# Will this change to a Trainium2 kernel pass its check?

The kernel runs 3 model parts in a row (persimmon, moonl, qwen317) on the 8 cores of one Trainium2 chip. It is written with Tile and Bass and kept as a source tree under src/, which a build step joins into one file. The check builds it, runs it in the instruction-level simulator with the race detector on, and compares the outputs with a reference. The source before the change passes.

## The change

~~~diff
--- a/src/ending.py
+++ b/src/ending.py
@@ -20,47 +20,50 @@
                 x.stack_rows(m.recv5[:, :WIDTH], out[112:128, :WIDTH])
             x.scatter(getattr(m, f"recv{t}")[:, :WIDTH], out[:, :WIDTH])
     with job.section():
-        normed = middle.norm_rows(job, 1, sum_banks)
+        normed = middle.norm_rows(job, middle.sum_rows(job, 1, sum_banks))
         for i, fill in enumerate(left):
             fill(m.banks[2 + i % 2])
         own = middle.flip(job, 1, normed, m.banks[4:6])
         middle.split_tokens(job, normed)
+        qwen317_plan.load_weights(job, [projected])
     x.gather(m.group1[:], own[:])
-    pages = persimmon_tail.pages(job)
-    x.to_first(pages)
     job.act.preload_act_table_set("silu_and_others")
     with job.section():
-        gate_up.blocks(0, range(2))
-        normed = middle.norm_rows(job, 2, sum_banks)
-        gated = gate_up.blocks(0, range(2, HIDDEN_BLOCKS))
+        gate_up.blocks(0, range(3))
+        normed = middle.norm_rows(job, middle.sum_rows(job, 2, sum_banks))
+        gated = gate_up.blocks(0, range(3, HIDDEN_BLOCKS))
         job.result([m.group0], [gated])
         own = middle.flip(job, 2, normed, m.banks[4:6])
         enter.selections(job)
         prepare.tables(job)
     x.gather(m.group2[:], own[:])
     x.stack_rows(m.splits[:].rearrange("p j n -> p (j n)"), m.split_rows[16:32].rearrange("p j n -> p (j n)"))
+    pages = persimmon_tail.pages(job)
+    x.to_first(pages[:2])
     with job.tc.If(job.rank < 1):
-        x.store(job.outs[0], pages, range(len(pages)))
+        x.store(job.outs[0], pages[:2], range(2))
     with job.section():
         gated = gate_up.blocks(1, range(HIDDEN_BLOCKS))
         job.result([m.group1], [gated])
-    with job.section():
-        qwen317_plan.load_weights(job, [projected])
     down(4, 0, 1)
     with job.section():
         gate_up.blocks(2, range(2))
+        copies = enter.pick(job, m.recv5, m.splits, banks)
+    x.to_first(pages[2:])
+    with job.section():
         prepare.clear(job, [attended])
-        copies = enter.pick(job, m.recv5, m.splits, banks)
         gate_up.blocks(2, range(2, 3))
         enter.flip(job, copies, flip_bank)
         gated = gate_up.blocks(2, range(3, HIDDEN_BLOCKS))
         job.result([m.group2], [gated])
         enter.measure(job, copies)
-        project.project(job, m.banks[5])
+        read = project.project(job, m.banks[5])
         qwen317_plan.load_values(job, [gated])
-        finish.clear(job, [gated])
+    with job.tc.If(job.rank < 1):
+        x.store(job.outs[0], pages[2:], range(2, 6))
     down(2, 3)
     with job.section():
+        finish.clear(job, [read])
         scored = attend.scores(job, m.banks[6], flip_bank)
         softened = attend.soften(job, m.banks[6], scored)
         tail.rows_out(job, 1, m.ring(5, 7))
--- a/src/moonl/enter.py
+++ b/src/moonl/enter.py
@@ -5,14 +5,19 @@
 from src.common.tables import column
 from src.moonl.config import BLOCKS, EPS, LATENT, LATENT_BLOCKS, WIDTH, rows
 Op, Act = mybir.AluOpType, mybir.ActivationFunctionType
-def norm(job, part, src, wait, normed):
+def measure(job, part, src, wait, normed):
     room, src, out = job.mem.room3, src[part, :], normed[part, :]
     job.touch(normed, room)
     hold(job.act, *wait, job.normed2_read)
     squared = job.A.tick(job.act.activation(out, src, Act.Square, accum_out=room[part, 0:1]))
-    scaled = inverse_root(job, room[part, 1:2], room[part, 0:1], 1.0 / WIDTH, EPS, squared, part.start)
-    hold(job.dve, scaled)
-    return job.V.tick(job.dve.tensor_scalar(out, src, room[part, 1:2], None, Op.mult))
+    return inverse_root(job, room[part, 1:2], room[part, 0:1], 1.0 / WIDTH, EPS, squared, part.start)
+def scale(job, part, src, measured, normed):
+    job.touch(normed, job.mem.room3)
+    hold(job.dve, measured)
+    scales = job.mem.room3[part, 1:2]
+    return job.V.tick(job.dve.tensor_scalar(normed[part, :], src[part, :], scales, None, Op.mult))
+def norm(job, part, src, wait, normed):
+    return scale(job, part, src, measure(job, part, src, wait, normed), normed)
 def flip(job, half, normed, ready, gain, banks):
     m, n = job.mem, rows(half)
     out = getattr(m, f"own{half}")
--- a/src/moonl/middle.py
+++ b/src/moonl/middle.py
@@ -3,13 +3,13 @@
 from src.common.fold import fold
 from src.common.order import hold
 from src.common.tables import column
+from src.moonl import enter
 from src.moonl.config import BLOCKS, WIDTH
-from src.moonl.enter import norm
 Op, Act = mybir.AluOpType, mybir.ActivationFunctionType
 PIECES = (((0, (0, 1), slice(0, 32)),), ((1, (1,), slice(0, 32)),), ((1, (0,), slice(0, 16)), (0, (2,), slice(32, 48))))
 FLIPPED = ((32, slice(None)), (32, slice(1, 2)), (48, slice(0, 3, 2)))
-def norm_rows(job, group, banks):
-    m, normed = job.mem, []
+def sum_rows(job, group, banks):
+    m, summed = job.mem, []
     for half, tiles, part in PIECES[group]:
         x, res = getattr(m, f"rows{half}"), getattr(m, f"res2{half}")
         received = [getattr(m, f"recv{3 * half + j}") for j in tiles]
@@ -18,8 +18,10 @@
         places = [(j, r[:, :WIDTH]) for j, r in zip(tiles, received)]
         marks, read = fold(job, places, part.stop, WIDTH, banks, x, res, None, part.start)
         job.result(received, [read])
-        normed.append(norm(job, part, res, marks, m.middle_normed))
-    return normed
+        summed.append((part, res, enter.measure(job, part, res, marks, m.middle_normed)))
+    return summed
+def norm_rows(job, summed):
+    return [enter.scale(job, part, res, measured, job.mem.middle_normed) for part, res, measured in summed]
 def flip(job, group, normed, banks):
     m, (rows, keep) = job.mem, FLIPPED[group]
     out = getattr(m, f"owngroup{group}")
--- a/src/moonl/plan.py
+++ b/src/moonl/plan.py
@@ -58,7 +58,7 @@
     put("qraw", (128, 384), BF16, 138496, (7, 7))
     put("yrows0", (48, 1536), BF16, 103424, (10, 11))
     put("yrows1", (32, 1536), BF16, 46080, (10, 11))
-    put("split_rows", (32, 2, 1536), BF16, 173056, (9, 10))
+    put("split_rows", (32, 2, 1536), BF16, 173056, (9, 9))
     put("splits", (128, 2, 1536), BF16, 39936, (9, 11))
     for t in range(5):
         put(f"leaf{t}", (128, 1536), BF16, 90112 + 3072 * (t - 3) if t > 2 else 139264 + 3072 * t, (10, 11) if t > 2 else (11, 11))
--- a/src/moonl/program.py
+++ b/src/moonl/program.py
@@ -6,13 +6,14 @@
     def fill(self):
         if self.fillers:
             self.fillers.pop(0)(self.job.mem.banks[4 if self.last % 2 else 5])
+    def one(self):
+        done, self.last = next(self.steps), self.last + 1
+        return done
     def tile(self):
         self.fill()
-        while True:
-            done, self.last = next(self.steps), self.last + 1
-            if done:
-                return done
+        while not (done := self.one()):
             self.fill()
+        return done
 def attention_and_middle(job, steps, fillers):
     m, x = job.mem, job.exchange
     run = Steps(job, steps, 1)
@@ -26,11 +27,11 @@
     tile(ORDER[1])
     tile(ORDER[2])
     with job.section():
-        normed = middle.norm_rows(job, 0, m.ring(2, 3))
+        summed = middle.sum_rows(job, 0, m.ring(2, 3))
+        assert run.one() is None
+        own = middle.flip(job, 0, middle.norm_rows(job, summed), m.banks[4:6])
+    x.gather(m.group0[:], own[:])
     tile(ORDER[3])
-    with job.section():
-        own = middle.flip(job, 0, normed, m.banks[4:6])
-    x.gather(m.group0[:], own[:])
     tile(ORDER[4])
     assert next(steps, None) is None
 
--- a/src/persimmon/plan.py
+++ b/src/persimmon/plan.py
@@ -56,8 +56,8 @@
     put("flipped1", (128, 16, 48), BF16, 195072, (1, 4))
     put("rows0", (48, 2048), BF16, 196608, (0, 11))
     put("rows1", (48, 2048), BF16, 200704, (0, 11))
-    for t in range(6):
-        put(f"page{t}", (128, 2048), BF16, 49152 + 4096 * t, (9, 9))
+    for t, at in enumerate((98304, 102400, 173056, 177152, 24576, 28672)):
+        put(f"page{t}", (128, 2048), BF16, at, (9, 9) if t < 2 else (10, 10))
     put("table16", (128, 560), BF16, 204800, (0, 11))
     put("vec_cols", (128, 128), F32, 205920, (0, 11))
     put("bias_rows", (33, 2048), BF16, 206432, (1, 7))
--- a/src/qwen317/plan.py
+++ b/src/qwen317/plan.py
@@ -9,9 +9,9 @@
 def place(mem):
     put = mem.place
     put("kcache", (128, 16, 512), BF16, 106496, (7, 11))
-    put("wqkv3", (128, 16, 512), BF16, 57344, (10, 11))
-    put("wo3", (128, 2, 2048), BF16, 49152, (10, 11))
-    put("spread_o", (128, 2, 8, 128), BF16, 28672, (11, 11))
+    put("wqkv3", (128, 16, 512), BF16, 57344, (8, 10))
+    put("wo3", (128, 2, 2048), BF16, 49152, (8, 11))
+    put("spread_o", (128, 2, 8, 128), BF16, 57344, (11, 11))
     put("vcache", (128, 16, 4, 128), BF16, 73728, (10, 11))
     put("spread_q", (128, 16, 32), BF16, 98304, (10, 11))
     put("spread_p", (128, 4, 16, 32), BF16, 99328, (10, 11))
@@ -23,7 +23,7 @@
     put("twice3", (128, 2, 32), BF16, 139104, (9, 11))
     put("x3", (32, 2048), BF16, 122880, (10, 11))
     put("width_gain3", (128, 16), BF16, 210216 // 32 * 32 + 32, (8, 11))
-    put("partials3", (128, 8, 1, 256), BF16, 24576, (11, 11))
+    put("partials3", (128, 8, 1, 256), BF16, 33792, (11, 11))
     put("squares3", (32, 2048), BF16, 126976, (11, 11))
     put("y3", (128, 256), BF16, 177152, (11, 11))
     put("y2", (128, 256), BF16, 177664, (11, 11))
--- a/src/qwen317/project.py
+++ b/src/qwen317/project.py
@@ -32,4 +32,5 @@
     hold(dve, last, scaled)
     spread = m.stats3[:, 4:6].unsqueeze(2).broadcast_to([ROWS, 2, HEAD])
     job.qk3_ready = V.tick(dve.tensor_tensor(m.qkr3[:], m.turned3[:], spread, Op.mult))
+    return full
 
--- a/src/schedule.py
+++ b/src/schedule.py
@@ -20,7 +20,7 @@
         moonl_plan.load_attention(job, [mark])
     with job.tc.manual_schedule():
         opened = persimmon_program.opening(job, VECTORS)
-        with job.exchange.block([t[:] for t in buffers], sends=36):
+        with job.exchange.block([t[:] for t in buffers], sends=37):
             persimmon_program.attention_and_up(job, *opened, attended, raised)
             units, steps, projected = handover.down_and_entry(job)
             fillers = ending.fillers(job)
~~~

## Review

The change moves page, spread_o and partials3 in memory, changes the phases of wqkv3, wo3 and split_rows at their old addresses, and reorders sections. Which bytes and phases do the moonl tensors take?

~~~text
$ cat -n src/moonl/plan.py | sed -n '1,80p'
1	import concourse.bass as bass
2	import numpy as np
3	from src.common import attend
4	from src.common.arena import BF16, F32
5	EIGHT, FOUR = ("core_a", "core_b", "hbm"), ("core_a", "core_b")
6	SHARDS = {
7	    "moonl_w_q": (None, FOUR),
8	    "moonl_w_lift": (None, FOUR),
9	    "moonl_w_o": (FOUR, None),
10	    "moonl_w_gate": (None, EIGHT),
11	    "moonl_w_up": (None, EIGHT),
12	    "moonl_w_down": (EIGHT, None),
13	}
14	VECTORS = [f"moonl_{n}" for n in ("g_a", "g_c", "g_m")]
15	def place(mem):
16	    put = mem.place
17	    put("tokens0", (128, 8, 12, 48), BF16, 24576, (5, 7))
18	    put("tokens1", (128, 8, 12, 32), BF16, 33792, (5, 7))
19	    put("group0", (128, 8, 12, 32), BF16, 24576, (8, 9))
20	    put("group1", (128, 8, 12, 16), BF16, 30720, (8, 9))
21	    put("group2", (128, 8, 12, 32), BF16, 33792, (8, 9))
22	    put("latent0", (128, 8, 4, 48), BF16, 39936, (5, 7))
23	    put("latent1", (128, 8, 4, 32), BF16, 43008, (5, 7))
24	    put("v2", (128, 5, 256), BF16, 45056, (7, 8))
25	    put("krT", (128, 5, 128), BF16, 47616, (7, 8))
26	    put("wq2", (128, 12, 384), BF16, 49152, (1, 7))
27	    put("wkv", (128, 12, 448), BF16, 58368, (1, 7))
28	    put("wlift", (128, 3, 512), BF16, 69120, (1, 7))
29	    put("wgu", (128, 12, 1024), BF16, 73728, (5, 9))
30	    put("wo2", (128, 2, 1536), BF16, 98304, (5, 8))
31	    put("wdn2", (128, 4, 1536), BF16, 139264, (7, 10))
32	    put("qnT", (128, 2, 5, 128), BF16, 151552, (7, 8))
33	    put("knT", (128, 2, 5, 128), BF16, 154112, (7, 8))
34	    put("hid2T", (128, 4, 5, 128), BF16, 151552, (9, 10))
35	    put("res20", (48, 1536), F32, 156672, (8, 11))
36	    put("res21", (32, 1536), F32, 164864, (8, 11))
37	    attend.place(mem, "m_", 173056, (8, 8))
38	    put("own0", (128, 12, 48), BF16, 193536, (5, 7))
39	    put("ownlat0", (128, 4, 48), BF16, 194688, (5, 7))
40	    put("own1", (128, 12, 32), BF16, 195072, (5, 7))
41	    put("ownlat1", (128, 4, 32), BF16, 195840, (5, 7))
42	    put("owngroup0", (128, 12, 32), BF16, 193536, (8, 10))
43	    put("owngroup1", (128, 12, 16), BF16, 194304, (8, 10))
44	    put("owngroup2", (128, 12, 32), BF16, 194688, (8, 10))
45	    put("entry_normed", (48, 1536), BF16, 156672, (6, 7))
46	    put("middle_normed", (48, 1536), BF16, 130048, (8, 9))
47	    put("lat32", (48, 128), F32, 104448, (5, 7))
48	    put("latn", (48, 512), BF16, 104960, (5, 7))
49	    put("room3", (128, 8), F32, 210816, (5, 11))
50	    put("own_angles", (48, 2, 2, 32), BF16, 210848, (1, 7))
51	    put("angles2", (128, 2, 5, 32), BF16, 211104, (1, 7))
52	    put("odd_flag", (128, 1), F32, 211744, (0, 8))
53	    put("qrT", (128, 5, 128), BF16, 122880, (7, 8))
54	    put("wide_angles", (128, 2, 5, 128), BF16, 176896, (5, 7))
55	    put("latp", (128, 3, 5, 128), BF16, 173056, (7, 7))
56	    put("qt", (128, 384), F32, 135424, (7, 7))
57	    put("qx", (128, 384), F32, 136960, (7, 7))
58	    put("qraw", (128, 384), BF16, 138496, (7, 7))
59	    put("yrows0", (48, 1536), BF16, 103424, (10, 11))
60	    put("yrows1", (32, 1536), BF16, 46080, (10, 11))
61	    put("split_rows", (32, 2, 1536), BF16, 173056, (9, 10))
62	    put("splits", (128, 2, 1536), BF16, 39936, (9, 11))
63	    for t in range(5):
64	        put(f"leaf{t}", (128, 1536), BF16, 90112 + 3072 * (t - 3) if t > 2 else 139264 + 3072 * t, (10, 11) if t > 2 else (11, 11))
65	    for i in range(2):
66	        put(f"turn2_{i}", (128, 5, 128), F32, 124160 + 2560 * i, (7, 7))
67	        put(f"silu{i}", (128, 384), F32, 162816 + 8192 * i, (9, 10))
68	def load_projections(job, after):
69	    m, ins, load = job.mem, job.ins, job.stream.load
70	    job.touch(m.wq2, m.wkv, m.wlift, m.angles2, m.own_angles, m.odd_flag)
71	    odd = job.rank % 2
72	    by_block = lambda name: ins[f"moonl_{name}"].rearrange("(k p) c -> p k c", p=128)
73	    job.wkv_mark = load(m.wkv[:], by_block("w_kv"), after)
74	    job.wq2_marks = []
75	    for h in range(2):
76	        for first, width, at in ((0, 128, 128 * h), (128, 64, 256 + 64 * h)):
77	            src = by_block("w_q")[:, :, bass.ds(odd * 192 + (192 * h + first), width)]
78	            job.wq2_marks.append(load(m.wq2[:, :, at : at + width], src, after))
79	    job.wlift_mark = load(m.wlift[:], by_block("w_lift")[:, :, bass.ds(odd * 256, 512)], after)
80	    job.angle2_marks = []
~~~

Which bytes and phases do the qwen317 tensors take?

~~~text
$ cat -n src/qwen317/plan.py | sed -n '1,80p'
1	import numpy as np
2	from src.common.arena import BF16, F32
3	EIGHT = ("core_a", "core_b", "hbm")
4	SHARDS = {
5	    **{f"qwen317_w_{n}": (None, EIGHT) for n in "qkv"},
6	    **{f"qwen317_{n}_past": (None, EIGHT, None, None) for n in "kv"},
7	    "qwen317_w_o": (EIGHT, None),
8	}
9	def place(mem):
10	    put = mem.place
11	    put("kcache", (128, 16, 512), BF16, 106496, (7, 11))
12	    put("wqkv3", (128, 16, 512), BF16, 57344, (10, 11))
13	    put("wo3", (128, 2, 2048), BF16, 49152, (10, 11))
14	    put("spread_o", (128, 2, 8, 128), BF16, 28672, (11, 11))
15	    put("vcache", (128, 16, 4, 128), BF16, 73728, (10, 11))
16	    put("spread_q", (128, 16, 32), BF16, 98304, (10, 11))
17	    put("spread_p", (128, 4, 16, 32), BF16, 99328, (10, 11))
18	    put("gain3", (32, 2, 128), BF16, 206432, (8, 11))
19	    put("angles3", (32, 2, 64), BF16, 206944, (8, 11))
20	    put("turn3", (32, 2, 2, 128), F32, 207200, (8, 11))
21	    put("pick", (32, 242), F32, 209248, (8, 11))
22	    put("place3", (32, 240), BF16, 138624, (9, 11))
23	    put("twice3", (128, 2, 32), BF16, 139104, (9, 11))
24	    put("x3", (32, 2048), BF16, 122880, (10, 11))
25	    put("width_gain3", (128, 16), BF16, 210216 // 32 * 32 + 32, (8, 11))
26	    put("partials3", (128, 8, 1, 256), BF16, 24576, (11, 11))
27	    put("squares3", (32, 2048), BF16, 126976, (11, 11))
28	    put("y3", (128, 256), BF16, 177152, (11, 11))
29	    put("y2", (128, 256), BF16, 177664, (11, 11))
30	    put("h3T", (128, 16, 32), BF16, 131072, (11, 11))
31	    put("qk3", (32, 2, 128), F32, 132096, (11, 11))
32	    put("v3", (32, 128), F32, 133120, (11, 11))
33	    put("turned3", (32, 2, 128), F32, 133632, (11, 11))
34	    put("crossed3", (32, 2, 128), F32, 134656, (11, 11))
35	    put("junk3", (32, 128), F32, 135680, (11, 11))
36	    put("qkr3", (32, 2, 128), BF16, 136192, (11, 11))
37	    put("stats3", (32, 16), F32, 136704, (11, 11))
38	    put("p3", (32, 512), BF16, 136768, (11, 11))
39	    put("mix3", (32, 128), F32, 137792, (11, 11))
40	    put("mixr3", (32, 128), BF16, 138304, (11, 11))
41	def load_keys(job, parts, after):
42	    m = job.mem
43	    job.touch(m.kcache)
44	    src = job.ins["qwen317_k_past"].rearrange("b o (p j) e -> p (b o) (j e)", j=4)
45	    for i in parts:
46	        job.kcache_marks[i] = job.stream.load(m.kcache[:, 4 * i : 4 * i + 4, :], src[:, 4 * i : 4 * i + 4], after)
47	def load_values(job, after):
48	    m = job.mem
49	    job.touch(m.vcache)
50	    src = job.ins["qwen317_v_past"].rearrange("b o (p j) e -> p (b o) j e", j=4)
51	    job.vcache_marks = [job.stream.load(m.vcache[:, 4 * i : 4 * i + 4], src[:, 4 * i : 4 * i + 4], after) for i in range(4)]
52	def load_weights(job, after):
53	    m, load = job.mem, job.stream.load
54	    job.touch(m.wqkv3, m.wo3)
55	    job.wqkv3_marks = []
56	    for n, at, width in (("q", 0, 256), ("k", 256, 128), ("v", 384, 128)):
57	        w = job.ins[f"qwen317_w_{n}"].rearrange("(p k) c -> p k c", k=16)
58	        job.wqkv3_marks.append(load(m.wqkv3[:, :, at : at + width], w, after))
59	    wo = job.ins["qwen317_w_o"].rearrange("(k p) c -> p k c", p=128)
60	    job.wo3_mark = load(m.wo3[:], wo, after)
61	def load_small(job, after):
62	    m, ins, load = job.mem, job.ins, job.stream.load
63	    job.touch(m.gain3, m.angles3, m.pick, m.width_gain3)
64	    job.small3_marks = [load(m.width_gain3[:], ins["qwen317_g_a"].rearrange("(p k) -> p k", k=16), after)]
65	    for j, n in enumerate(("g_qn", "g_kn")):
66	        g = ins[f"qwen317_{n}"].rearrange("(o c) -> o c", o=1).broadcast_to([32, 128])
67	        job.small3_marks.append(load(m.gain3[:, j, :], g, after))
68	    for j, n in enumerate(("cos", "sin")):
69	        job.small3_marks.append(load(m.angles3[:, j, :], ins[f"qwen317_{n}"].broadcast_to([32, 64]), after))
70	    table, rows = np.zeros((32, 242), np.float32), np.arange(32)
71	    table[rows, rows % 2] = 1.0
72	    table[rows, 2 + 112 + rows // 2] = 0.5
73	    pick = job.nc.inline_tensor(table, name="pick")
74	    job.small3_marks.append(load(m.pick[:], pick[:, :], after))
~~~

The plans show new neighbours: spread_o over wqkv3, partials3 over group2. How do the steps, fills and banks run in src/moonl/program.py?

~~~text
$ cat -n src/moonl/program.py | sed -n '1,50p'
1	from src.moonl import middle
2	from src.moonl.config import ORDER, WIDTH
3	class Steps:
4	    def __init__(self, job, steps, last):
5	        self.job, self.steps, self.last, self.fillers = job, steps, last, []
6	    def fill(self):
7	        if self.fillers:
8	            self.fillers.pop(0)(self.job.mem.banks[4 if self.last % 2 else 5])
9	    def tile(self):
10	        self.fill()
11	        while True:
12	            done, self.last = next(self.steps), self.last + 1
13	            if done:
14	                return done
15	            self.fill()
16	def attention_and_middle(job, steps, fillers):
17	    m, x = job.mem, job.exchange
18	    run = Steps(job, steps, 1)
19	    def tile(t):
20	        with job.section():
21	            _, rows, copies = run.tile()
22	            job.result([rows], copies)
23	        x.scatter(getattr(m, f"recv{t}")[:, :WIDTH], rows[:, :WIDTH])
24	    tile(ORDER[0])
25	    run.fillers = fillers
26	    tile(ORDER[1])
27	    tile(ORDER[2])
28	    with job.section():
29	        normed = middle.norm_rows(job, 0, m.ring(2, 3))
30	    tile(ORDER[3])
31	    with job.section():
32	        own = middle.flip(job, 0, normed, m.banks[4:6])
33	    x.gather(m.group0[:], own[:])
34	    tile(ORDER[4])
35	    assert next(steps, None) is None
~~~

Which marks does projected in src/handover.py stand for, and how do the attention steps come to be?

~~~text
$ cat -n src/handover.py | sed -n '1,80p'
1	from src.common.attend import advance
2	from src.moonl import attention, enter, project
3	from src.moonl import plan as moonl_plan
4	from src.moonl.config import HALVES, ORDER, WIDTH, rows
5	from src.persimmon import mlp, tail
6	from src.qwen317 import plan as qwen317_plan
7	def norm_entry(job, half):
8	    m = job.mem
9	    job.tail_marks[half] = tail.rows_out(job, HALVES[half], m.ring(6, 7))[-1:]
10	    own = getattr(m, f"rows{half}")[:, :WIDTH]
11	    return enter.norm(job, slice(0, rows(half)), own, job.tail_marks[half], m.entry_normed)
12	def first_half(job, banks):
13	    m, x = job.mem, job.exchange
14	    for t in range(5):
15	        out = job.send_rows()
16	        with job.section():
17	            if t == 3:
18	                project.widen_angles(job)
19	                attention.silence_copy(job)
20	            if t == 4:
21	                normed = norm_entry(job, 0)
22	            copies, _ = mlp.down(job, t, out, banks, (job.up_ready, *job.wdn_marks))
23	            job.result([out], copies)
24	        x.scatter(getattr(m, f"recv{t}")[:], out[:])
25	    with job.section():
26	        own, flipped = enter.flip(job, 0, m.entry_normed, normed, "moonl_g_a", m.banks[4:6])
27	    x.gather(m.tokens0[:], own[:])
28	    return own, flipped
29	def second_half(job, banks, own, flipped):
30	    m, x, out = job.mem, job.exchange, job.send_rows()
31	    projection = project.Projection(job)
32	    with job.section():
33	        ready = enter.latent(job, 0, own, flipped, m.banks[6])
34	        first, _ = mlp.down(job, 5, out, banks, (), range(2))
35	        lat = enter.flip_latent(job, 0, ready, m.banks[7])
36	        job.touch(out)
37	    x.gather(m.latent0[:], lat[:])
38	    with job.section():
39	        normed = norm_entry(job, 1)
40	        rest, lowered = mlp.down(job, 5, out, banks, (), range(2, 4))
41	        job.result([out], [*first, *rest])
42	        own, flipped = enter.flip(job, 1, m.entry_normed, normed, "moonl_g_a", m.banks[4:6])
43	        moonl_plan.load_down(job, 0, [lowered])
44	    x.gather(m.tokens1[:], own[:])
45	    x.scatter(m.recv5[:], out[:])
46	    with job.section():
47	        project.turn_tables(job, m.banks[4], [lowered])
48	        ready = enter.latent(job, 1, own, flipped, m.banks[6])
49	        asked = projection.queries(0)
50	        job.result([m.tokens0], [asked])
51	        moonl_plan.load_down(job, 1, [asked])
52	        lat = enter.flip_latent(job, 1, ready, m.banks[7])
53	    x.gather(m.latent1[:], lat[:])
54	    return projection
55	def down_and_entry(job):
56	    m, banks = job.mem, job.mem.ring(0, 1, 2, 3)
57	    job.tail_marks, job.normed2_read, job.latn_read = [None, None], None, None
58	    job.wdn2_marks, job.kcache_marks = [None] * 2, [None] * 4
59	    projection = second_half(job, banks, *first_half(job, banks))
60	    units = attention.begin(job, projection.marks)
61	    steps = units.tiles(ORDER, job.send_rows)
62	    with job.section():
63	        projection.arrange(0)
64	        qwen317_plan.load_keys(job, (0, 1), [projection.keys_values(0)])
65	        advance(steps, 2)
66	        tail.rows_out(job, (5,), m.ring(4, 5, 7))
67	        advance(steps, 2)
68	        projection.banks, projection.swap_banks = m.ring(0, 1, 7), m.ring(4)
69	        asked = projection.queries(1)
70	        job.result([m.tokens1], [asked])
71	        projection.arrange(1)
72	        full = projection.keys_values(1)
73	        qwen317_plan.load_keys(job, (2, 3), [asked])
74	        qwen317_plan.load_small(job, [asked])
75	    return units, steps, full
~~~

The handover shows projected is the mark of keys_values(1), traced after queries(1); program.py shows one step would now run inside the norm section. Which memory does a single attention step use?

~~~text
$ cat -n src/moonl/attention.py | sed -n '1,80p'
1	from concourse import mybir
2	from src.common.attend import Attention
3	from src.common.order import hold
4	from src.moonl.config import HEADS, TURNED, VALUE
5	class View:
6	    prefix, heads, chunks, chunks_a_step = "m_", HEADS, 3, 2
7	    dve_copies = True
8	    def __init__(self, job, marks):
9	        self.mem, self.marks = job.mem, marks
10	        m = job.mem
11	        self.operands = [m.qnT, m.knT, m.qrT, m.krT], [m.v2], [m.wo2]
12	        self.out_marks = (job.wo2_ready,)
13	    def score_marks(self, tile):
14	        upto = slice(0, tile + 1)
15	        return [self.marks["qn"][tile], self.marks["qr"][tile], *self.marks["kn"][upto], *self.marks["kr"][upto]]
16	    def score_terms(self, head, tile, keys):
17	        m, part = self.mem, slice(TURNED * head, TURNED * head + TURNED)
18	        flat = lambda t: t.rearrange("p t i -> p (t i)")
19	        plain = (m.qnT[:, head, tile, :], flat(m.knT[:, head])[:, keys])
20	        return [plain, (m.qrT[part, tile, :], flat(m.krT[part])[:, keys])]
21	    def value_marks(self, tile):
22	        return self.marks["v"][: tile + 1]
23	    def values(self, head, block):
24	        return self.mem.v2[:, block, VALUE * head : VALUE * head + VALUE]
25	    def mix_place(self, head):
26	        return slice(0, 128), slice(128 * head, 128 * head + 128)
27	    def out_weights(self, block, cut):
28	        return self.mem.wo2[:, block, cut]
29	def silence_copy(job):
30	    m = job.mem
31	    job.touch(m.wo2, m.odd_flag)
32	    hold(job.pool, job.wo2_mark, job.flag_mark)
33	    rows = m.wo2[:, 0, :]
34	    job.wo2_ready = job.G.tick(job.pool.tensor_scalar(rows, rows, m.odd_flag[:], None, mybir.AluOpType.mult))
35	def begin(job, marks):
36	    return Attention(job, View(job, marks))
~~~

How do the generic units and tiles in src/common/attend.py yield steps?

~~~text
$ cat -n src/common/attend.py | sed -n '1,80p'
1	from concourse import mybir
2	from src.common.arena import BF16, F32
3	from src.common.order import Ring, Slot, hold
4	Op, Act = mybir.AluOpType, mybir.ActivationFunctionType
5	AX = mybir.AxisListType
6	def place(mem, prefix, at, phases):
7	    for i in range(2):
8	        mem.place(f"{prefix}probs{i}", (128, 768), BF16, at + 1536 * i, phases)
9	        mem.place(f"{prefix}probsT{i}", (128, 768), BF16, at + 3072 + 1536 * i, phases)
10	        mem.place(f"{prefix}mixT{i}", (128, 256), BF16, at + 6144 + 512 * i, phases)
11	    mem.place(f"{prefix}soft_room", (128, 8), F32, at + 7168, phases)
12	def advance(steps, n):
13	    for _ in range(n):
14	        assert next(steps) is None
15	def finish(steps):
16	    while (done := next(steps)) is None:
17	        pass
18	    return done
19	class Unit:
20	    def __init__(self, tile, head):
21	        self.tile, self.head, self.keys = tile, head, 128 * (tile + 1)
22	class Attention:
23	    def __init__(self, job, view):
24	        m = job.mem
25	        self.job, self.view = job, view
26	        self.score_banks = Ring([m.banks[0:2], m.banks[2:4]])
27	        self.flip_banks, self.mix_bank = m.ring(4, 5), m.banks[6]
28	        self.out_banks, self.late_banks = m.ring(7), m.ring(7, 0, 1, 2, 3)
29	        pair = lambda name: Ring([Slot(getattr(m, f"{view.prefix}{name}{i}")) for i in range(2)])
30	        self.probs, self.flips, self.mixes = pair("probs"), pair("probsT"), pair("mixT")
31	        self.room = getattr(m, f"{view.prefix}soft_room")
32	        self.rooms = Ring([self.room[:, 2 * i : 2 * i + 2] for i in range(4)])
33	        self.chunks, self.copies = [], []
34	    def tiles(self, tiles, send):
35	        units = [Unit(t, h) for t in tiles for h in range(self.view.heads)]
36	        n = len(units)
37	        for i in range(-2, n + 1):
38	            if i + 2 < n:
39	                self.scores(units[i + 2])
40	            if 0 <= i + 1 < n:
41	                self.soften(units[i + 1])
42	            done = [self.output(self.out_banks)] if len(self.chunks) > 1 and self.view.chunks_a_step > 1 else []
43	            if 0 <= i < n:
44	                self.flip(units[i])
45	            if i >= 1:
46	                self.mix(units[i - 1])
47	            if self.chunks:
48	                done.append(self.output(self.out_banks))
49	            if i >= 1 and units[i - 1].head == self.view.heads - 1:
50	                self.collect(units[i - 1], send())
51	            yield done[-1] if done else None
52	        while self.chunks:
53	            yield self.output(self.late_banks)
54	    def scores(self, u):
55	        job, pe = self.job, self.job.pe
56	        banks = self.score_banks.next()
57	        u.pair, u.banks = banks[0].pair, banks if u.keys > 512 else banks[:1]
58	        job.touch(u.pair, job.mem.table16, *self.view.operands[0])
59	        hold(pe, *(b.free for b in u.banks), *self.view.score_marks(u.tile))
60	        for start in range(0, u.keys, 512):
61	            stop = min(start + 512, u.keys)
62	            terms = self.view.score_terms(u.head, u.tile, slice(start, stop))
63	            for j, (q, k) in enumerate(terms):
64	                ends = stop < u.keys and j == len(terms) - 1
65	                pe.matmul(u.pair[:, start:stop], q, k, start=j == 0, stop=ends)
66	        u.scored = job.P.tick(pe.matmul(u.pair[:, u.keys - 128 : u.keys], job.ident, job.causal, start=False, stop=True))
67	    def soften(self, u):
68	        job = self.job
69	        u.probs, room = self.probs.next(), self.rooms.next()
70	        top, u.total = room[:, 0:1], room[:, 1:2]
71	        job.touch(u.pair, self.room, u.probs.t)
72	        u.p, s = u.probs.t[:, : u.keys], u.pair[:, : u.keys]
73	        hold(job.dve, u.scored)
74	        maxed = job.V.tick(job.dve.tensor_reduce(top, s, AX.X, Op.max, negate=True))
75	        hold(job.act, maxed, u.probs.free)
76	        u.exped = job.A.tick(job.act.activation(u.p, s, Act.Exp, bias=top, accum_out=u.total))
77	        for bank in u.banks:
78	            bank.free = u.exped
79	    def flip(self, u):
80	        job, dve, pe = self.job, self.job.dve, self.job.pe
~~~

Which banks and holds do flip and split_tokens in src/moonl/middle.py have?

~~~text
$ cat -n src/moonl/middle.py | sed -n '1,45p'
1	from concourse import mybir
2	from src.common.flip import flip_rows
3	from src.common.fold import fold
4	from src.common.order import hold
5	from src.common.tables import column
6	from src.moonl.config import BLOCKS, WIDTH
7	from src.moonl.enter import norm
8	Op, Act = mybir.AluOpType, mybir.ActivationFunctionType
9	PIECES = (((0, (0, 1), slice(0, 32)),), ((1, (1,), slice(0, 32)),), ((1, (0,), slice(0, 16)), (0, (2,), slice(32, 48))))
10	FLIPPED = ((32, slice(None)), (32, slice(1, 2)), (48, slice(0, 3, 2)))
11	def norm_rows(job, group, banks):
12	    m, normed = job.mem, []
13	    for half, tiles, part in PIECES[group]:
14	        x, res = getattr(m, f"rows{half}"), getattr(m, f"res2{half}")
15	        received = [getattr(m, f"recv{3 * half + j}") for j in tiles]
16	        job.touch(x, res)
17	        hold(job.dve, *job.tail_marks[half])
18	        places = [(j, r[:, :WIDTH]) for j, r in zip(tiles, received)]
19	        marks, read = fold(job, places, part.stop, WIDTH, banks, x, res, None, part.start)
20	        job.result(received, [read])
21	        normed.append(norm(job, part, res, marks, m.middle_normed))
22	    return normed
23	def flip(job, group, normed, banks):
24	    m, (rows, keep) = job.mem, FLIPPED[group]
25	    out = getattr(m, f"owngroup{group}")
26	    job.touch(m.middle_normed, m.vec_cols)
27	    block = lambda k: m.middle_normed[:rows, 128 * k : 128 * k + 128]
28	    gain = lambda k: column(job, "moonl_g_m", k)
29	    marks, job.normed2_read = flip_rows(job, block, rows, BLOCKS, banks, out, gain, None, normed, keep)
30	    job.result([out], marks)
31	    return out
32	def split_tokens(job, summed):
33	    m, act, dve = job.mem, job.act, job.dve
34	    job.touch(m.res21)
35	    hold(act, *summed)
36	    high = job.A.tick(act.activation(m.split_rows[:, 0, :], m.res21[:], Act.Copy))
37	    hold(dve, high)
38	    low = job.V.tick(dve.tensor_tensor(m.split_rows[:, 1, :], m.res21[:], m.split_rows[:, 0, :], Op.subtract))
39	    job.tail_marks[1] = [*job.tail_marks[1], low]
40	    job.result([m.split_rows], [low])
~~~

The step generator writes two output chunks in the step that now moves into the norm section, and only the tile's own section lists rows as a result. Does output touch the send rows that it writes, and which clocks guard them?

~~~text
$ cat -n src/common/attend.py | sed -n '79,140p'
79	    def flip(self, u):
80	        job, dve, pe = self.job, self.job.dve, self.job.pe
81	        hold(dve, u.exped)
82	        inverted = job.V.tick(dve.reciprocal(u.total, u.total))
83	        hold(dve, inverted)
84	        ready = job.V.tick(dve.tensor_scalar(u.p, u.p, u.total, None, Op.mult))
85	        u.bank = self.flip_banks.next()
86	        job.touch(u.bank.pair, self.room, u.probs.t, job.mem.table16)
87	        hold(pe, ready, u.bank.free)
88	        for k in range(u.tile + 1):
89	            cut = slice(128 * k, 128 * k + 128)
90	            last = pe.transpose(u.bank.b16[:, cut], u.p[:, cut], job.ident)
91	        u.probs.free = u.turned = job.P.tick(last)
92	    def mix(self, u):
93	        job, pe, view = self.job, self.job.pe, self.view
94	        u.flips = self.flips.next()
95	        job.touch(u.flips.t, self.mix_bank.pair, u.bank.pair, *view.operands[1])
96	        hold(job.dve, u.turned, u.flips.free)
97	        u.bank.free = job.V.tick(job.dve.tensor_copy(u.flips.t[:, : u.keys], u.bank.b16[:, : u.keys]))
98	        hold(pe, u.bank.free, *view.value_marks(u.tile))
99	        if u.head == 0:
100	            hold(pe, self.mix_bank.free)
101	        rows, cols = view.mix_place(u.head)
102	        for k in range(u.tile + 1):
103	            flipped = u.flips.t[:, 128 * k : 128 * k + 128]
104	            last = pe.matmul(self.mix_bank.f32[rows, cols], view.values(u.head, k), flipped, start=k == 0, stop=k == u.tile)
105	        u.flips.free = u.mixed = job.P.tick(last)
106	    def collect(self, u, out):
107	        job, slot = self.job, self.mixes.next()
108	        job.touch(slot.t, self.mix_bank.pair)
109	        hold(job.act, u.mixed, slot.free)
110	        self.mix_bank.free = job.A.tick(job.act.activation(slot.t[:], self.mix_bank.f32[:, :256], Act.Copy))
111	        self.chunks = [(u.tile, slot, self.mix_bank.free, out, n) for n in range(self.view.chunks)]
112	    def output(self, banks):
113	        job, pe, view = self.job, self.job.pe, self.view
114	        tile, slot, mixed, out, n = self.chunks.pop(0)
115	        bank, cut = banks.next(), slice(512 * n, 512 * n + 512)
116	        job.touch(bank.pair, slot.t, out, *view.operands[2])
117	        hold(pe, mixed, bank.free, *view.out_marks)
118	        for k in range(2):
119	            last = pe.matmul(bank.f32, slot.t[:, 128 * k : 128 * k + 128], view.out_weights(k, cut), start=k == 0, stop=k == 1)
120	        slot.free = self.read = job.P.tick(last)
121	        if (banks is self.late_banks or view.dve_copies) and n % 2:
122	            hold(job.dve, slot.free)
123	            bank.free = job.V.tick(job.dve.tensor_copy(out[:, cut], bank.f32))
124	        else:
125	            hold(job.act, slot.free)
126	            bank.free = job.A.tick(job.act.activation(out[:, cut], bank.f32, Act.Copy))
127	        self.copies.append(bank.free)
128	        if n == view.chunks - 1:
129	            copies, self.copies = self.copies, []
130	            return tile, out, copies
~~~

Output touches out and keeps its copy marks, so the send rows stay ordered. The generator's flip leaves a bank of 4 and 5 full until the next step's mix, and middle.flip gets banks 4 and 5. Which banks does flip_rows write, and what does it wait for?

~~~text
$ cat -n src/common/flip.py | sed -n '1,50p'
1	from concourse import mybir
2	from src.common.order import hold
3	Op, Act = mybir.AluOpType, mybir.ActivationFunctionType
4	def flip_rows(job, block, rows, blocks, banks, out, gain, bias=None, wait=(), keep=slice(None)):
5	    pe, half, marks = job.pe, (blocks + 1) // 2, []
6	    runs = lambda ap: ap.rearrange("p (j i) -> p j i", i=16)
7	    job.touch(job.mem.table16)
8	    hold(pe, *wait)
9	    for which, bank in enumerate(banks):
10	        ks = range(half) if which == 0 else range(half, blocks)
11	        job.touch(bank.pair)
12	        hold(pe, bank.free)
13	        for at, k in enumerate(ks):
14	            last = pe.transpose(bank.b16[:, rows * at : rows * at + rows], block(k), job.ident[:rows, :rows])
15	        full = job.P.tick(last)
16	        hold(job.dve if which else job.act, full)
17	        for at, k in enumerate(ks):
18	            piece, dst = runs(bank.b16[:, rows * at : rows * at + rows])[:, keep], runs(out[:, k, :])
19	            if which == 0:
20	                last = job.act.activation(dst, piece, Act.Identity, bias=bias(k) if bias else 0.0, scale=gain(k))
21	            elif bias:
22	                last = job.dve.tensor_scalar(dst, piece, gain(k), bias(k), Op.mult, Op.add)
23	            else:
24	                last = job.dve.tensor_scalar(dst, piece, gain(k), None, Op.mult)
25	        bank.free = (job.V if which else job.A).tick(last)
26	        marks.append(bank.free)
27	    return marks, full
~~~

What are ORDER and HEADS, which fix the number of units and the parity at the moved step?

~~~text
$ cat -n src/moonl/config.py | sed -n '1,40p'
1	TOKENS, TILES, WIDTH, BLOCKS = 640, 5, 1536, 12
2	HEADS, PLAIN, TURNED, VALUE = 2, 128, 64, 128
3	LATENT, LATENT_BLOCKS = 384, 3
4	HIDDEN_BLOCKS = 4
5	HALVES = ((0, 1, 2), (3, 4))
6	ORDER = (0, 1, 4, 3, 2)
7	GROUPS = ((0, 1), (4,), (3, 2))
8	HIDDEN_PLACES = {0: 0, 1: 1, 3: 2, 2: 3, 4: 4}
9	EPS = 1e-6
10	SCALE = 0.093819419
11	def rows(half):
12	    return 16 * len(HALVES[half])
~~~

ORDER and HEADS give ten units; the moved step 9 fills bank 5 with unit 9, and flip_rows waits for bank.free of an older reader, so it overwrites bank 5. Which engine does the full mark of src/qwen317/project.py, which finish.clear now waits for, belong to?

~~~text
$ cat -n src/qwen317/project.py | sed -n '1,36p'
1	from concourse import mybir
2	from src.common.norms import inverse_root
3	from src.common.order import hold
4	from src.qwen317.config import BLOCKS, EPS, HEAD, ROWS
5	Op, Act = mybir.AluOpType, mybir.ActivationFunctionType
6	def project(job, bank):
7	    m, pe, act, dve, V = job.mem, job.pe, job.act, job.dve, job.V
8	    job.touch(m.h3T, m.wqkv3, m.qk3, m.v3, m.turned3, m.crossed3, m.junk3, m.qkr3, m.stats3, m.turn3, bank.pair)
9	    hold(pe, job.h3_ready, bank.free, *job.wqkv3_marks)
10	    out = bank.f32[:ROWS, :]
11	    for k in range(BLOCKS):
12	        last = pe.matmul(out, m.h3T[:, k, :], m.wqkv3[:, k, :], start=k == 0, stop=k == BLOCKS - 1)
13	    full = job.P.tick(last)
14	    q, k = m.qk3[:, 0, :], m.qk3[:, 1, :]
15	    hold(dve, full, job.pick3_ready)
16	    first = V.tick(dve.tensor_scalar(q, out[:, :HEAD], m.stats3[:, 13:14], None, Op.mult))
17	    dve.tensor_scalar(k, out[:, 256:384], m.stats3[:, 1:2], None, Op.mult)
18	    dve.tensor_scalar(m.v3[:], out[:, 384:], m.stats3[:, 1:2], None, Op.mult)
19	    hold(dve, first)
20	    bank.free = V.tick(dve.scalar_tensor_tensor(q, out[:, HEAD:256], m.stats3[:, 14:15], q, Op.mult, Op.add))
21	    hold(act, bank.free)
22	    for j, x in enumerate((q, k)):
23	        squared = job.A.tick(act.activation(m.junk3[:], x, Act.Square, accum_out=m.stats3[:, 2 + j : 3 + j]))
24	        hold(act, squared)
25	    scaled = inverse_root(job, m.stats3[:, 4:6], m.stats3[:, 2:4], 1.0 / HEAD, EPS, squared)
26	    hold(dve, bank.free, job.turn3_ready)
27	    dve.tensor_tensor(m.turned3[:], m.qk3[:], m.turn3[:, 0], Op.mult)
28	    dve.tensor_tensor(m.crossed3[:, :, :64], m.qk3[:, :, 64:], m.turn3[:, 1, :, :64], Op.mult)
29	    last = V.tick(dve.tensor_tensor(m.crossed3[:, :, 64:], m.qk3[:, :, :64], m.turn3[:, 1, :, 64:], Op.mult))
30	    hold(dve, last)
31	    last = V.tick(dve.tensor_tensor(m.turned3[:], m.turned3[:], m.crossed3[:], Op.add))
32	    hold(dve, last, scaled)
33	    spread = m.stats3[:, 4:6].unsqueeze(2).broadcast_to([ROWS, 2, HEAD])
34	    job.qk3_ready = V.tick(dve.tensor_tensor(m.qkr3[:], m.turned3[:], spread, Op.mult))
~~~

Does the mark of keys_values in src/moonl/project.py cover the reads of wq2, wkv and wlift?

~~~text
$ cat -n src/moonl/project.py | sed -n '50,112p'
50	        hold(pe, *job.wq2_marks)
51	        raw = m.qraw[:, :width]
52	        bank, full = self.columns(half, lambda k: m.wq2[:, k, 256:], BLOCKS, source)
53	        hold(act, full, self.turned)
54	        dst = by_tile(raw.rearrange("p (t c) -> p t c", t=len(tiles)))
55	        bank.free = copied = job.A.tick(act.activation(dst, by_core(bank.f32[:, :width]), Act.Copy))
56	        for h in range(HEADS):
57	            bank, full = self.columns(half, lambda k: m.wq2[:, k, PLAIN * h : PLAIN * h + PLAIN], BLOCKS, source)
58	            hold(act, full)
59	            dst = by_tile(m.qnT[:, h, part, :])
60	            bank.free = job.A.tick(act.activation(dst, by_core(bank.f32[:, :width]), Act.Copy, scale=SCALE))
61	            self.note("qn", half, bank.free)
62	        swapped = self.swap_banks.next()
63	        job.touch(swapped.pair)
64	        hold(pe, copied, swapped.free)
65	        done = job.P.tick(pe.matmul(swapped.f32[:, :width], swap(job), raw, start=True, stop=True))
66	        flat = lambda t: t[:, part, :].rearrange("p t c -> p (t c)")
67	        hold(dve, copied, job.turn2_ready)
68	        dve.tensor_tensor(m.qt[:, :width], raw, flat(m.turn2_0), Op.mult)
69	        hold(dve, done)
70	        swapped.free = V.tick(dve.tensor_tensor(m.qx[:, :width], swapped.f32[:, :width], flat(m.turn2_1), Op.mult))
71	        hold(dve, swapped.free)
72	        self.turned = V.tick(dve.tensor_tensor(flat(m.qrT), m.qt[:, :width], m.qx[:, :width], Op.add))
73	        self.note("qr", half, self.turned)
74	        return full
75	    def arrange(self, half):
76	        job, m, dve, tiles = self.job, self.job.mem, self.job.dve, HALVES[half]
77	        latent, part = getattr(m, f"latent{half}"), slice(tiles[0], tiles[-1] + 1)
78	        job.touch(m.krT, m.latp)
79	        by_tile = lambda ap: ap.rearrange("p t (r i) -> p r t i", r=8)
80	        for k in range(LATENT_BLOCKS + 1):
81	            dst = m.latp[:, k, part, :] if k < LATENT_BLOCKS else m.krT[:, part, :]
82	            moved = dve.tensor_copy(by_tile(dst), latent[:, :, k, :].rearrange("p r (t i) -> p r t i", i=16))
83	        self.moved = job.V.tick(moved)
84	        self.note("kr", half, self.moved)
85	        job.result([latent], [self.moved])
86	    def keys_values(self, half):
87	        job, m, pe, dve, act, tiles = self.job, self.job.mem, self.job.pe, self.job.dve, self.job.act, HALVES[half]
88	        part, width = slice(tiles[0], tiles[-1] + 1), 128 * len(tiles)
89	        job.touch(m.wlift, m.knT, m.v2, m.latp)
90	        hold(pe, job.wlift_mark, self.moved)
91	        source = lambda k: m.latp[:, k, part, :].rearrange("p t c -> p (t c)")
92	        for h in range(HEADS):
93	            bank, full = self.columns(half, lambda k: m.wlift[:, k, 256 * h : 256 * h + PLAIN], LATENT_BLOCKS, source)
94	            hold(act, full)
95	            dst = m.knT[:, h, part, :].rearrange("p t c -> p (t c)")
96	            bank.free = job.A.tick(act.activation(dst, bank.f32[:, :width], Act.Copy))
97	            self.note("kn", half, bank.free)
98	        values = m.wlift[:].rearrange("p k (h e) -> p k h e", h=HEADS)
99	        for t in tiles:
100	            bank = self.banks.next()
101	            job.touch(bank.pair)
102	            hold(pe, bank.free)
103	            for k in range(LATENT_BLOCKS):
104	                last = pe.matmul(bank.f32[:, :256], m.latp[:, k, t, :], values[:, k, :, PLAIN:], start=k == 0, stop=k == LATENT_BLOCKS - 1)
105	            full = job.P.tick(last)
106	            hold(dve, full)
107	            bank.free = self.marks["v"][t] = job.V.tick(dve.tensor_copy(m.v2[:, t, :], bank.f32[:, :256]))
108	        return full
~~~

project.full and keys_values' full are PE marks, so the moved loads and clear close. One question left is whether running middle.flip between steps 9 and 10 lets bank 5 be overwritten while unit 9's flipped probabilities are still needed.

## Verdict

1. Weight moves: wqkv3 and wo3 (49152 to 73728) now load early over wq2, wkv and wlift; their wait is keys_values(1)'s mark, a tensor-engine mark traced after queries(1) (handover.py 69-72, project.py 93-108). Closed.
2. spread_o over wqkv3: finish.clear waits for full of project.py 13, after the last wqkv3 matmul. Closed.
3. Step moved into the norm section, with middle.flip now before step 10: after the four advances (steps -2 to 1), tiles ORDER[0..2] end at steps 4, 6 and 8, so run.one() is step 9. It returns None and writes two chunks, touched and kept in copies. Closed.
4. Attention flips alternate banks 4 and 5 (attend.py 27, 85). Step 9 transposes unit 9 (tile 2, 384 keys) into bank 5; mix copies it out at step 10. Before the change middle.flip ran after step 10, with both banks empty.
5. Now flip_rows with banks 4 and 5 transposes 6 blocks of 32 columns (0 to 192) into bank 5. Its wait, bank.free, is an older reader's mark, since unit 9's is set only by mix. Nothing deadlocks; DVE waits for full before its copies, so step 10's DVE read is ordered and reads normed rows in place of probabilities. Tile 2 comes out wrong. This fires.

Forecast: wrong values.

## The check

~~~text
tile_stack_persimmon_moonl_qwen317.py: 43 modules, 2005 lines
Relative error of output 0 in the simulator: 3.856e-03
Relative error of output 1 in the simulator: 5.085e+00
Relative error of output 2 in the simulator: 5.058e-03
E   AssertionError: relative error 5.084569e+00 > 2e-2 in output 1
E   assert 5.084568512462851 < 0.02
1 failed
~~~

## Finding the cause

The run gave wrong values in output 1 alone, with outputs 0 and 2 near 4e-3 and 5e-3, in line with bank 5 being overwritten. Does moving the group 0 flip to banks 0 and 1 bring output 1 below the bound of 2e-2?

Output 1 has relative error 5.08 against a bound of 2e-2. In src/moonl/program.py the change runs run.one(), attention step 9, before middle.flip(..., m.banks[4:6]). Step 9 transposes unit 9's probabilities into bank 5 (src/common/attend.py lines 85 to 91). The copy out of bank 5 is in mix, which comes at step 10, in tile(ORDER[3]). flip_rows waits on bank.free, which still names an older reader, and so writes six blocks of 32 columns over the first 192 of unit 9's 384 columns. mix then reads normed rows instead of probabilities for tile 2, head 1. Banks 0 and 1 hold no live scores at step 9: unit 8's were softened at step 7, unit 9's lie in bank 2 and were softened at step 8.

~~~diff
--- a/src/moonl/program.py
+++ b/src/moonl/program.py
@@ -29,7 +29,7 @@
     with job.section():
         summed = middle.sum_rows(job, 0, m.ring(2, 3))
         assert run.one() is None
-        own = middle.flip(job, 0, middle.norm_rows(job, summed), m.banks[4:6])
+        own = middle.flip(job, 0, middle.norm_rows(job, summed), m.banks[0:2])
     x.gather(m.group0[:], own[:])
     tile(ORDER[3])
     tile(ORDER[4])
~~~

The check likely passes: outputs 0 and 2 stay as they are and output 1 falls to some 5e-3. Banks 0 and 1 carry their free marks through flip_rows, so the late output chunks that use them afterwards wait for the flip's copies.

~~~text
tile_stack_persimmon_moonl_qwen317.py: 43 modules, 2005 lines
Relative error of output 0 in the simulator: 3.856e-03
Relative error of output 1 in the simulator: 5.331e-03
Relative error of output 2 in the simulator: 5.058e-03
1 passed
~~~

## Why

In src/moonl/program.py the change runs attention step 9, through run.one(), before middle.flip for group 0, which still received banks 4 and 5. Step 9 transposes unit 9's probabilities into bank 5, and mix copies them out at step 10. flip_rows in src/common/flip.py waits for bank.free, which mix renews for unit 9 only at step 10, so its transposes overwrite 192 of the 384 columns. In the changed kernel output 1 alone exceeded the bound, at 5.085. With that flip moved to banks 0 and 1 as the sole edit, output 1 fell to 5.331e-03 and the check passed. Here the group 0 flip spoiled output 1 when it used a bank that step 9 had filled and mix had not yet emptied; it held when it came after that mix, or used banks 0 and 1.

Read before the verdict: src/moonl/plan.py:1-80, src/qwen317/plan.py:1-80, src/moonl/program.py:1-50, src/handover.py:1-80, src/moonl/attention.py:1-80, src/common/attend.py:1-80, src/moonl/middle.py:1-45, src/common/attend.py:79-140, src/common/flip.py:1-50, src/moonl/config.py:1-40, src/qwen317/project.py:1-36, src/moonl/project.py:50-112.
